# Will this change to a Trainium2 kernel pass its check?

The kernel runs 3 model parts in a row (bitnet, griffin, tinyllama) on the 8 cores of one Trainium2 chip. It is written with Tile and Bass and kept as a source tree under src/, which a build step joins into one file. The check builds it, runs it in the instruction-level simulator with the race detector on, and compares the outputs with a reference. The source before the change passes.

## The change

~~~diff
--- a/src/common/stream.py
+++ b/src/common/stream.py
@@ -18,8 +18,8 @@
         self.gate = Line(f.tc, "gate")
         self.turn = 0
         self.fine = False
-    def issue(self, s, loads, after=None, engine=None, share=WIDE):
-        engine = engine or self.f.nc.sync
+    def issue(self, s, loads, after=None, engine=None, share=WIDE, depth=None):
+        engine, flying = engine or self.f.nc.sync, []
         if after and loads:
             engine.wait_ge(after[0].sem, after[1])
         for tensor, parts in loads:
@@ -28,7 +28,10 @@
             if line.at:
                 engine.wait_ge(line.sem, line.at)
             for out, src in (piece for part in parts for piece in self.pieces(*part, share)):
-                line.up(engine.dma_start(out=out, in_=src), 16)
+                if depth and len(flying) == depth:
+                    earlier, count = flying.pop(0)
+                    engine.wait_ge(earlier.sem, count)
+                flying.append((line, line.up(engine.dma_start(out=out, in_=src), 16)))
             s.finish(line, line.at, tensor)
     def pieces(self, out, src, share):
         if not self.fine or len(out.shape) != 3 or out.shape[0] < 64:
@@ -38,10 +41,10 @@
         cuts = max(1, row // share) if count == rows else 1
         spans, width = [slice(rows * k // count, rows * (k + 1) // count) for k in range(count)], out.shape[2] // cuts
         return [(out[:, span, width * c : width * (c + 1)], src[:, span, width * c : width * (c + 1)]) for span in spans for c in range(cuts)]
-    def load(self, name, loads, engine=None, behind=(), share=WIDE):
+    def load(self, name, loads, engine=None, behind=(), share=WIDE, depth=None):
         with section(self.f, name) as s:
             if behind:
                 sp = self.f.nc.sync
                 s.finish(self.gate, self.gate.up(sp.keepalive_nop([sp.lower_ap(t[:]) for t in behind])), *behind)
-            self.issue(s, loads, engine=engine, share=share)
+            self.issue(s, loads, engine=engine, share=share, depth=depth)
 
--- a/src/griffin/gate_up.py
+++ b/src/griffin/gate_up.py
@@ -11,19 +11,19 @@
         for h in (0, 1):
             for j in (0, 1):
                 bank_of(f, g, w, h, j, 0)
-            normed = norm(f, g, s, h)
-            s.finish(f.pe, f.pe.at, (g.zG0, g.zG1)[h][0])
+            s.finish(f.pe, f.pe.up(bank_of(f, g, w, 1, 0, 1)) if h else f.pe.at + 1, (g.zG0, g.zG1)[h][0])
+        ready = f.pe.at
+        normed = [norm(f, g, s, h) for h in (1, 0)][-1]
         load(f, CURVES)
         f.nc.vector.wait_ge(f.act.sem, normed)
         for h, j in ((1, 0), (1, 1), (0, 0)):
-            finish(f, g, w, s, h, j)
+            finish(f, g, w, s, h, j, ready if (h, j) == (1, 0) else f.pe.up(bank_of(f, g, w, h, j, 1)))
         s.finish(f.pe, f.pe.at, f.banks[BANKS[0][1]])
 def last(f, g, w):
     with section(f, "griffin_gate_last") as s:
-        finish(f, g, w, s, 0, 1)
+        finish(f, g, w, s, 0, 1, f.pe.up(bank_of(f, g, w, 0, 1, 1)))
         load(f, LOGS)
-def finish(f, g, w, s, h, j):
-    ready = f.pe.up(bank_of(f, g, w, h, j, 1))
+def finish(f, g, w, s, h, j, ready):
     leave(f, g, s, h, j, ready)
     s.finish(f.pe, ready, (g.zG0, g.zG1)[h][1], w.wmg0, w.wmu0, w.wmg1, w.wmu1)
 def bank_of(f, g, w, h, j, far):
--- a/src/schedule.py
+++ b/src/schedule.py
@@ -82,7 +82,7 @@
         down.parts(f, b, w)
         shares(wire, (b.sum0, down.sources(b, 0)), (b.sum1, down.sources(b, 1)))
         late = griffin_loads.gate_r(f, gw) + griffin_loads.gate_i(f, gw) + griffin_loads.out(f, gw) + griffin_hidden[2:]
-        f.stream.load("griffin_weights", late + griffin_loads.down(f, gw), behind=[b.sum1], share=THIN)
+        f.stream.load("griffin_weights", late + griffin_loads.down(f, gw), behind=[b.sum1], share=HALF, depth=3)
         down.sums(f, b, g)
         halves(wire, (g.xG0, g.xG1), (g.z0, g.z1), "s0 h0 s1 s2 h1", squares=(g.statsx, g.row))
     down.keep_rest(f, b)
@@ -118,7 +118,7 @@
         griffin_mix_out.squares(f, g, 1)
         halves(wire, (g.zG0, g.zG1), (g.zz0, g.zz1), "s0 h0 s1 s2 h1", squares=(g.statsz, g.row))
     keys, values = tiny_loads.past(f, e)
-    f.stream.load("behind_z1", [keys] + tiny_loads.queries(f, tw), behind=g.zG0)
+    f.stream.load("keys_queries", [keys] + tiny_loads.queries(f, tw), share=HALF, depth=3)
     warm.wait(f, "z1", 2)
     back, rows = f.place("bitnet_back", hand_back.PLAN), hand_back.landing(f)
     own, last = f.place("griffin_back", griffin_back.PLAN), griffin_back.landing(f)
~~~

## Review

The change touches the stream's issue function, the order in griffin gate_up, and two loads in schedule.py. What does src/common/stream.py hold before the change, and which semaphore does each transfer raise?

~~~text
$ cat -n src/common/stream.py | sed -n '1,60p'
1	from concourse import bass
2	from src.common.lines import Line, section
3	RING = 8
4	WIDE = 16384
5	HALF = 8192
6	THIN = 4096
7	def near_far(f, t, src, view, cols=slice(None), out=slice(None)):
8	    half, parts = src.shape[0] // 2, []
9	    for other in (False, True):
10	        rows = src[bass.ds(f.ids.die(f.nc.sync, other) * half, half), cols]
11	        n = t.shape[1] // 2
12	        parts.append((t[:, n * other : n * (other + 1), out], view(rows)))
13	    return (t, parts)
14	class Stream:
15	    def __init__(self, f):
16	        self.f = f
17	        self.ring = [Line(f.tc, f"load{i}") for i in range(RING)]
18	        self.gate = Line(f.tc, "gate")
19	        self.turn = 0
20	        self.fine = False
21	    def issue(self, s, loads, after=None, engine=None, share=WIDE):
22	        engine = engine or self.f.nc.sync
23	        if after and loads:
24	            engine.wait_ge(after[0].sem, after[1])
25	        for tensor, parts in loads:
26	            line = self.ring[self.turn % RING]
27	            self.turn += 1
28	            if line.at:
29	                engine.wait_ge(line.sem, line.at)
30	            for out, src in (piece for part in parts for piece in self.pieces(*part, share)):
31	                line.up(engine.dma_start(out=out, in_=src), 16)
32	            s.finish(line, line.at, tensor)
33	    def pieces(self, out, src, share):
34	        if not self.fine or len(out.shape) != 3 or out.shape[0] < 64:
35	            return [(out, src)]
36	        rows, row = out.shape[1], out.shape[0] // 16 * out.shape[2] * 2
37	        count = min(rows, max(1, round(rows * row / share)))
38	        cuts = max(1, row // share) if count == rows else 1
39	        spans, width = [slice(rows * k // count, rows * (k + 1) // count) for k in range(count)], out.shape[2] // cuts
40	        return [(out[:, span, width * c : width * (c + 1)], src[:, span, width * c : width * (c + 1)]) for span in spans for c in range(cuts)]
41	    def load(self, name, loads, engine=None, behind=(), share=WIDE):
42	        with section(self.f, name) as s:
43	            if behind:
44	                sp = self.f.nc.sync
45	                s.finish(self.gate, self.gate.up(sp.keepalive_nop([sp.lower_ap(t[:]) for t in behind])), *behind)
46	            self.issue(s, loads, engine=engine, share=share)
~~~

The old issue raises one ring line by 16 per piece at line 31 and waits at line 29 for the line's full count, so the new wait on an earlier piece's count may be met by a later piece of the same line. What do Line.up, section and finish do in src/common/lines.py?

~~~text
$ cat -n src/common/lines.py | sed -n '1,80p'
1	from contextlib import contextmanager
2	class Line:
3	    def __init__(self, tc, name):
4	        self.sem, self.at = tc.alloc_semaphore(name), 0
5	    def up(self, inst, by=1):
6	        inst.then_inc(self.sem, by)
7	        self.at += by
8	        return self.at
9	class Section:
10	    def __init__(self):
11	        self.done = {}
12	    def finish(self, line, value, *tensors):
13	        self.done.setdefault((line.sem, value), []).extend(t[:] for t in tensors)
14	@contextmanager
15	def section(f, name):
16	    lines = f.engines + f.stream.ring + [f.stream.gate]
17	    for line in lines:
18	        line.at = 0
19	    s = Section()
20	    with f.tc.tile_critical(name=name, done=s.done):
21	        yield s
22	        for line in lines:
23	            if line.at:
24	                s.done.setdefault((line.sem, line.at), [])
~~~

The stream file showed that a ring line is reused after eight tensors and is waited on only in full. What does the schedule place ahead of the two changed loads?

~~~text
$ cat -n src/schedule.py | sed -n '1,80p'
1	from src.bitnet import attend, down, gate_up, hand_back, lift, mix_out
2	from src.bitnet import loads as bitnet_loads
3	from src.bitnet.config import HALF as TOKENS_HALF
4	from src.bitnet.config import SOURCES
5	from src.bitnet.config import SPEC as BITNET_SPEC
6	from src.bitnet.plan import BACK, FRONT, WEIGHTS
7	from src.common import consts, tables, vectors, warm
8	from src.common.exchange import Piece, Share, gather, row
9	from src.common.frame import ORDERED
10	from src.common.stream import HALF, THIN
11	from src.griffin import branches, gates, prepare
12	from src.griffin import down as griffin_down
13	from src.griffin import gate_up as griffin_gate_up
14	from src.griffin import hand_back as griffin_back
15	from src.griffin import loads as griffin_loads
16	from src.griffin import mix_out as griffin_mix_out
17	from src.griffin.config import SPEC as GRIFFIN_SPEC
18	from src.griffin.plan import PLAN as GRIFFIN
19	from src.griffin.plan import WEIGHTS as GRIFFIN_WEIGHTS
20	from src.tinyllama import attend as tiny_attend
21	from src.tinyllama import loads as tiny_loads
22	from src.tinyllama import mix_out as tiny_mix_out
23	from src.tinyllama import prepare as tiny_prepare
24	from src.tinyllama import qkv, residual
25	from src.tinyllama.config import SPEC as TINYLLAMA_SPEC
26	from src.tinyllama.config import TOKENS as LAST
27	from src.tinyllama.plan import EARLY, LATE
28	from src.tinyllama.plan import WEIGHTS as TINYLLAMA_WEIGHTS
29	SPECS = {**BITNET_SPEC, **GRIFFIN_SPEC, **TINYLLAMA_SPEC}
30	STAGGERED = ((1, 0), (1, 1), (2, 0), (1, 2), (2, 1), (1, 3), (2, 2), (2, 3))
31	def run(f):
32	    m, b, w = f.place("front", FRONT), f.place("back", BACK), f.place("bitnet_w", WEIGHTS)
33	    g, gw = f.place("griffin", GRIFFIN), f.place("griffin_w", GRIFFIN_WEIGHTS)
34	    e, t, tw = f.place("early", EARLY), f.place("late", LATE), f.place("tinyllama_w", TINYLLAMA_WEIGHTS)
35	    f.vectors = f.place("vector", vectors.PLAN)
36	    with f.tc.manual_schedule(engines=ORDERED):
37	        bitnet(f, m, b, w, g, gw, e)
38	        tinyllama(f, e, t, tw, g, *griffin(f, b, w, g, gw, e, t, tw))
39	def bitnet(f, m, b, w, g, gw, e):
40	    hidden, lower = bitnet_loads.gate_weights(f, w), bitnet_loads.down_weights(f, w)
41	    griffin_hidden = griffin_loads.hidden(f, gw)
42	    f.stream.load("bitnet_tokens", bitnet_loads.tokens(f, m), engine=f.nc.scalar)
43	    f.stream.load("bitnet_first", [vectors.first_load(f)])
44	    f.ids.read(f.nc.sync)
45	    tables.load_alone(f, tables.LOGS)
46	    f.stream.load("bitnet_tables", bitnet_loads.tables(f, m), engine=f.nc.scalar)
47	    consts.make(f)
48	    tiny_prepare.mask(f, e)
49	    lift.clear(f, m)
50	    down.clear_repeats(f, w)
51	    f.ids.read(f.nc.vector)
52	    f.stream.load("bitnet_heads", bitnet_loads.heads(f, w))
53	    vectors.turn(f, True)
54	    lift.run(f, m, w)
55	    f.stream.fine = True
56	    heads = [Piece(m.mixG0, m.mix0[:]), Piece(m.mixG1, m.mix1[:]), shared_head(m)]
57	    with gather(f, spreads=[m.mixG0, m.mixG1, m.mixG2, b.zG0, b.zG1, b.zG2, (b.stats, b.stats)], hops=4, spares=[m.spare[:]], local=[m.kvG]) as wire:
58	        large, small = bitnet_loads.out_weights(f, w), bitnet_loads.own_columns(f, m) + vectors.rest_loads(f, 2)
59	        attend.first(f, m, w, [small[0], large[0], *small[1:3], large[1], small[3]])
60	        f.stream.load("bitnet_gate", hidden, share=HALF)
61	        f.stream.load("bitnet_lower", lower, share=THIN)
62	        spare = (f.consts.zero[:16, :8], m.spare)
63	        wire.hops([Piece((m.kvG, m.kvG), m.kv[:], place=lambda t, r, far: t[:], senders=SOURCES, spare=spare, local=True)], [(1, 0)])
64	        attend.step(f, m, w)
65	        wire.hops(heads[:1], [(1, 0), (2, 0)])
66	        attend.last_two(f, m)
67	        wire.hops(heads[1:], [(1, 0), (1, 1), (2, 0), (2, 1)])
68	        f.ids.read(f.nc.tensor)
69	        mix_out.early(f, m, w, 0)
70	        lift.turn_own(f, m)
71	        vectors.turn(f, False)
72	        prepare.taps(f, g)
73	        warm.wait(f, "mix1", 3)
74	        mix_out.early(f, m, w, 1)
75	        warm.wait(f, "mix2", 2)
76	        mix_out.last(f, m, b, w)
77	        exchange(wire, (b.zG0, b.zG1, b.zG2), (b.z0, b.z1, b.z2), squares=(b.stats, b.row))
78	    f.stream.load("behind_z", griffin_loads.branches(f, gw) + griffin_hidden[:2], behind=b.zG2[:1])
79	    warm.wait(f, "z", 8)
80	    with gather(f, spreads=[g.xG0, g.xG1, (g.statsx, g.statsx)], shares=[b.sum0, b.sum1], hops=2) as wire:
~~~

The stream file showed that behind issues a keepalive nop on the sync engine and finishes the named tiles by the gate line. What stands from line 80 of the schedule on?

~~~text
$ cat -n src/schedule.py | sed -n '80,159p'
80	    with gather(f, spreads=[g.xG0, g.xG1, (g.statsx, g.statsx)], shares=[b.sum0, b.sum1], hops=2) as wire:
81	        gate_up.run(f, b, w)
82	        down.parts(f, b, w)
83	        shares(wire, (b.sum0, down.sources(b, 0)), (b.sum1, down.sources(b, 1)))
84	        late = griffin_loads.gate_r(f, gw) + griffin_loads.gate_i(f, gw) + griffin_loads.out(f, gw) + griffin_hidden[2:]
85	        f.stream.load("griffin_weights", late + griffin_loads.down(f, gw), behind=[b.sum1], share=THIN)
86	        down.sums(f, b, g)
87	        halves(wire, (g.xG0, g.xG1), (g.z0, g.z1), "s0 h0 s1 s2 h1", squares=(g.statsx, g.row))
88	    down.keep_rest(f, b)
89	    prepare.run(f, g)
90	def shared_head(m):
91	    half = lambda x, r: x[..., TOKENS_HALF * (r % 2) : TOKENS_HALF * (r % 2 + 1)]
92	    return Piece(m.mixG2, m.mix2[:], place=lambda t, r, far: half(t[:, r % 4 // 2], r), part=half)
93	def exchange(wire, landings, sources, squares, small=False, **more):
94	    pieces = [Piece(landing, source[:], small=small) for landing, source in zip(landings, sources)]
95	    order = [(1, i) for i in range(len(pieces) + 1)] + [(2, i) for i in range(len(pieces)) if not small]
96	    wire.hops(pieces + [row(*squares)], order, **more)
97	def halves(wire, landings, sources, order, squares=None):
98	    pieces = [Piece(landing, source[:]) for landing, source in zip(landings, sources)] + ([row(*squares)] if squares else [])
99	    wire.hops(pieces, [("sh".index(step[0]) + 1, int(step[1])) for step in order.split()])
100	def shares(wire, *sums):
101	    order = [(die, i) for i in range(len(sums)) for die in (0, 1)]
102	    wire.hops([Share(*one) for one in sums], order)
103	def griffin(f, b, bw, g, w, e, t, tw):
104	    with gather(f, spreads=[g.uG0, g.uG1]) as wire:
105	        branches.run(f, g, w)
106	        halves(wire, (g.uG0, g.uG1), (g.u0, g.u1), "s0 h0 s1 h1")
107	        warm.wait(f, "u", 3, bank=2)
108	    with gather(f, spreads=[g.mG0, g.mG1, g.zG0, g.zG1, (g.statsz, g.statsz)], hops=2) as wire:
109	        gates.run(f, g, w)
110	        halves(wire, (g.mG0, g.mG1), (g.m0, g.m1), "s0 h0 s1 h1")
111	        f.ids.read(f.nc.scalar)
112	        down.rest_parts(f, b, bw, range(4), (5, 6, 1, 2))
113	        griffin_mix_out.run(f, g, w, b.y, 0)
114	        down.rest_parts(f, b, bw, range(4, 7), (7, 4, 5))
115	        griffin_mix_out.squares(f, g, 0)
116	        griffin_mix_out.run(f, g, w, b.y, 1)
117	        down.rest_parts(f, b, bw, range(7, 8), (6,))
118	        griffin_mix_out.squares(f, g, 1)
119	        halves(wire, (g.zG0, g.zG1), (g.zz0, g.zz1), "s0 h0 s1 s2 h1", squares=(g.statsz, g.row))
120	    keys, values = tiny_loads.past(f, e)
121	    f.stream.load("behind_z1", [keys] + tiny_loads.queries(f, tw), behind=g.zG0)
122	    warm.wait(f, "z1", 2)
123	    back, rows = f.place("bitnet_back", hand_back.PLAN), hand_back.landing(f)
124	    own, last = f.place("griffin_back", griffin_back.PLAN), griffin_back.landing(f)
125	    with gather(f, spreads=[t.xG, (e.stats, e.stats)], shares=[g.sum1, g.sum0, b.sum2], home=[rows[:], last[128:, :]], hops=5) as wire:
126	        shares(wire, (b.sum2, down.sources(b, 2)))
127	        griffin_gate_up.run(f, g, w)
128	        griffin_down.parts(f, g, w, 1)
129	        shares(wire, (g.sum1, griffin_down.sources(g, 1)))
130	        f.stream.load("behind_sum1", tiny_loads.keys_values(f, tw) + [values], behind=[g.sum1], share=HALF)
131	        griffin_gate_up.last(f, g, w)
132	        tiny_prepare.rotation(f, t)
133	        griffin_down.parts(f, g, w, 0)
134	        shares(wire, (g.sum0, griffin_down.sources(g, 0)))
135	        down.rest_sums(f, b)
136	        griffin_down.second(f, g, e)
137	        exchange(wire, (t.xG,), (e.z,), squares=(e.stats, e.row), small=True, settle=True)
138	        hand_back.turn(f, b, back)
139	        griffin_back.turn(f, g, own, 1)
140	        home = [(lambda r: hand_back.own_place(rows, r), back.own[:]), (lambda r: hand_back.shared_place(rows, r), back.shared[:])]
141	        home += [(lambda r: griffin_back.place(last, 1, r), own.own1[:])]
142	        wire.hops((), (), home=home, filled=[rows[:], last[128:, :]])
143	    residual.turn(f, g, e)
144	    tiny_prepare.turn_keys(f, e, range(12), (7, 0, 1, 7, 0, 1, 6, 5, 7, 6, 5, 7))
145	    return own, rows, last
146	def tinyllama(f, e, t, w, g, own, rows, last):
147	    t = t.__class__({**vars(t), **vars(e)})
148	    f.stream.load("behind_x3", tiny_loads.out(f, w), behind=t.xG)
149	    with gather(f, spreads=[t.mixG], home=[t.yG[:LAST], last[:128, :]], hops=3) as wire:
150	        qkv.run(f, t, w)
151	        hand_back.store(f, rows)
152	        griffin_back.store(f, last, 1)
153	        tiny_attend.weights(f, t)
154	        tiny_attend.values(f, t)
155	        wire.hops([Piece(t.mixG, t.mix[:], small=True)], [(1, 0)])
156	        griffin_down.first(f, g)
157	        griffin_back.turn(f, g, own, 0)
158	        wire.hops((), (), home=[(lambda r: griffin_back.place(last, 0, r), own.own0[:])], filled=[last[:128, :]])
159	        griffin_back.store(f, last, 0)
~~~

Line.up returns the running count, and section resets every engine and ring line. The changed keys load lies between the z1 gather and the back gather, at line 121. Hazards named: an in-flight count met by other pieces, memory of keys and queries under a live tile once the gate is gone, and PSUM banks or normed counts in gate_up. What does the old gate_up order?

~~~text
$ cat -n src/griffin/gate_up.py | sed -n '1,80p'
1	from concourse import mybir
2	from src.common.lines import section
3	from src.common.norm import inverse_root, spread
4	from src.common.tables import CURVES, LOGS, load
5	from src.griffin.config import WIDTH
6	from src.griffin.feed import feed, pair, side_by_side, twice
7	ACT, OP = mybir.ActivationFunctionType, mybir.AluOpType
8	BANKS, NORM = ((4, 5), (6, 7)), (0, 3)
9	def run(f, g, w):
10	    with section(f, "griffin_gate") as s:
11	        for h in (0, 1):
12	            for j in (0, 1):
13	                bank_of(f, g, w, h, j, 0)
14	            normed = norm(f, g, s, h)
15	            s.finish(f.pe, f.pe.at, (g.zG0, g.zG1)[h][0])
16	        load(f, CURVES)
17	        f.nc.vector.wait_ge(f.act.sem, normed)
18	        for h, j in ((1, 0), (1, 1), (0, 0)):
19	            finish(f, g, w, s, h, j)
20	        s.finish(f.pe, f.pe.at, f.banks[BANKS[0][1]])
21	def last(f, g, w):
22	    with section(f, "griffin_gate_last") as s:
23	        finish(f, g, w, s, 0, 1)
24	        load(f, LOGS)
25	def finish(f, g, w, s, h, j):
26	    ready = f.pe.up(bank_of(f, g, w, h, j, 1))
27	    leave(f, g, s, h, j, ready)
28	    s.finish(f.pe, ready, (g.zG0, g.zG1)[h][1], w.wmg0, w.wmu0, w.wmg1, w.wmu1)
29	def bank_of(f, g, w, h, j, far):
30	    bank = f.banks[BANKS[h][j]]
31	    for i, weights in enumerate(((w.wmg0, w.wmg1), (w.wmu0, w.wmu1))):
32	        outputs = [(bank[:, 256 * i + 128 * k : 256 * i + 128 * (k + 1)], 2 * j + k, i == k == 0) for k in (0, 1)]
33	        inst = feed(f, outputs, weights, (g.zG0, g.zG1)[h], far, first=not far, last=bool(far))
34	    return inst
35	def norm(f, g, s, h):
36	    bank, rbc = f.banks[NORM[h]], (g.rbc0, g.rbc1)[h]
37	    summed = spread(f, bank[:, :128], g.statsz, 128 * h)
38	    f.nc.scalar.wait_ge(f.pe.sem, summed)
39	    normed = inverse_root(f, rbc[:], bank[:, :128], WIDTH)
40	    s.finish(f.pe, summed, g.statsz, f.consts.ones32)
41	    s.finish(f.act, normed, bank, f.consts.eps)
42	    return normed
43	def leave(f, g, s, h, j, ready):
44	    nc, bank, rbc = f.nc, f.banks[BANKS[h][j]], (g.rbc0, g.rbc1)[h]
45	    t, gel, v = ((g.t0, g.gel0, g.v0), (g.t1, g.gel1, g.v1))[j]
46	    out = ((g.hid00, g.hid01), (g.hid10, g.hid11))[h][j]
47	    nc.vector.wait_ge(f.pe.sem, ready)
48	    at = f.dve.up(nc.vector.tensor_tensor(out=t[:], in0=pair(bank), in1=twice(rbc), op=OP.mult))
49	    nc.scalar.wait_ge(f.dve.sem, at)
50	    n = f.act.up(nc.scalar.activation(out=gel[:], in_=t[:], func=ACT.Gelu_apprx_tanh))
51	    at = f.dve.up(nc.vector.tensor_tensor(out=v[:], in0=pair(bank, 256), in1=twice(rbc), op=OP.mult))
52	    nc.vector.wait_ge(f.dve.sem, at)
53	    nc.vector.wait_ge(f.act.sem, n)
54	    at = f.dve.up(nc.vector.tensor_tensor(out=out[:], in0=gel[:], in1=v[:], op=OP.mult))
55	    s.finish(f.act, n, t)
56	    s.finish(f.dve, at, out, t, gel, v, rbc, bank)
~~~

The gate_up lines showed that bank_of sets f.pe counts only by up at line 26, so f.pe.at + 1 at h = 0 in the new code names the count raised by the h = 1 up. Which pages of docs speak of a SemaphoreRace, of waits that several transfers can meet, or of a count raised by more than one transfer?

~~~text
$ grep -rnE 'SemaphoreRace|semaphore race|intermediate (value|count)|partial (value|count|wait)|same semaphore|completion semaphore' docs
(library or docs, not printed)
~~~

The search pointed to line 152 of the DMA page under docs/trainium-docs/engines, on two transfers in flight that share one semaphore. What is the rule there, and does the detector report it?

~~~text
$ cat -n docs/trainium-docs/engines/05-dma-engines.md | sed -n '138,185p'
(library or docs, not printed)
~~~

The DMA page says at line 152 that two transfers in flight on one semaphore let a count of 16(k+1) be met before transfer k has landed. It did not say whether the simulator reports it. The next deciding fact is how many pieces one tensor of the changed loads becomes. What tensors and parts do past and queries of the tinyllama loads hand to the changed keys load?

~~~text
$ cat -n src/tinyllama/loads.py | sed -n '1,50p'
1	from concourse import bass
2	from src.common.stream import near_far
3	def past(f, t):
4	    return [(x, [(x[:], f.ins[f"tinyllama_{n}_past"][:, 0].rearrange("b (p j) e -> p b (j e)", j=5))]) for n, x in (("k", t.k), ("v", t.runs))]
5	def keys_values(f, w):
6	    parts = []
7	    for i, name in enumerate(("tinyllama_w_k", "tinyllama_w_v")):
8	        parts += near_far(f, w.wkv, f.ins[name], chunks, out=slice(64 * i, 64 * i + 64))[1]
9	    return [(w.wkv, parts)]
10	def queries(f, w):
11	    src, loads = f.ins["tinyllama_w_q"], []
12	    for other, t in enumerate((w.wq0, w.wq1)):
13	        rows = src[bass.ds(f.ids.die(f.nc.sync, bool(other)) * 1024, 1024), :]
14	        loads.append((t, [(t[:], chunks(rows))]))
15	    return loads
16	def chunks(rows):
17	    return rows.rearrange("(k p) c -> p k c", p=128)
18	def out(f, w):
19	    return [near_far(f, w.wo, f.ins["tinyllama_w_o"], chunks)]
~~~

near_far hands two parts per tensor, both on one ring line, and queries hands two [128, 8, 512] views, wq0 and wq1, each of which line 36 to 38 of the stream cuts into eight row pieces at HALF on one line, as fine is set at schedule line 55. The 4th DMA then waits for 16 with three pieces in flight. Where is the tinyllama k tile, now that no gate on zG0 holds the load back?

~~~text
$ cat -n src/tinyllama/plan.py | sed -n '1,45p'
1	from src.common.arena import F32, landing
2	EARLY = {
3	    "stats": ("fix", 5408, [8, 48], F32),
4	    "row": ("last", 19648, [1, 48], F32),
5	    "z": ("fix", 5792, [128, 2, 48]),
6	    "mask": ("fix", 5984, [128, 2, 24]),
7	    "sq": ("last", 19456, [128, 2, 48]),
8	    "k": ("deep", 0, [128, 24, 320]),
9	    "runs": ("deep", 15360, [128, 24, 320]),
10	    "v": ("stem", 0, [128, 5, 24, 64]),
11	    "kT": ("tail", 0, [128, 12, 640]),
12	    "x": ("front", 14176, [64, 256]),
13	}
14	LATE = {
15	    **landing("xG", "stem", 20480, [128, 4, 2, 48]),
16	    **landing("mixG", "front", 1536, [128, 4, 4, 24]),
17	    "mixT": ("front", 8992, [128, 2, 4, 4, 24]),
18	    "yG": ("front", 3072, [64, 8, 256]),
19	    "rbc": ("front", 7168, [128, 24], F32),
20	    "qn": ("front", 7264, [128, 4, 24]),
21	    "kvn": ("front", 7456, [128, 24]),
22	    "q": ("front", 7520, [128, 6, 96]),
23	    "k2": ("front", 8672, [128, 24]),
24	    "v2": ("front", 8736, [24, 2, 64]),
25	    "p0": ("front", 8992, [128, 664]),
26	    "p1": ("front", 10336, [128, 664]),
27	    "pT": ("front", 11680, [128, 5, 192]),
28	    "pTn": ("front", 13600, [24, 192]),
29	    "mix": ("front", 13984, [128, 4, 24]),
30	    "y": ("front", 14688, [64, 256]),
31	    "part": ("front", 15200, [128, 8], F32),
32	    "peak": ("front", 15232, [128, 2], F32),
33	    "rot": ("front", 15360, [128, 128]),
34	    "inv": ("front", 15616, [128, 192], F32),
35	}
36	WEIGHTS = {
37	    "wq0": ("last", 0, [128, 8, 512]),
38	    "wq1": ("last", 8192, [128, 8, 512]),
39	    "wkv": ("deep", 30720, [128, 16, 128]),
40	    "wo": ("front", 24576, [128, 16, 256]),
41	}
~~~

k is cut into round(24 * 5120 / 8192) = 15 pieces on one line. Where do the griffin zG, rbc, statsz, sum and weight tiles lie, and does any share bytes with k, wq0 or wq1?

~~~text
$ cat -n src/griffin/plan.py | sed -n '1,65p'
1	from src.common.arena import F32, landing
2	PLAN = {
3	    "diag": ("fix", 3200, [128, 2, 4, 128]),
4	    "soft": ("fix", 5248, [128, 2], F32),
5	    "half_r": ("fix", 5280, [128, 2], F32),
6	    "half_i": ("fix", 5312, [128, 2], F32),
7	    "bsum": ("fix", 5344, [128, 2], F32),
8	    "tmp": ("fix", 5376, [128, 2], F32),
9	    "statsx": ("fix", 1280, [8, 256], F32),
10	    "statsz": ("last", 16384, [8, 256], F32),
11	    "row": ("last", 18432, [1, 256], F32),
12	}
13	for _h in (0, 1):
14	    PLAN.update({
15	        f"m{_h}": ("work", 512 * _h, [128, 2, 128]),
16	        f"zz{_h}": ("work", 1024 + 512 * _h, [128, 2, 128]),
17	        f"sq{_h}": ("work", 3840 + 512 * _h, [128, 2, 128]),
18	        f"z{_h}": ("work", 4864 + 512 * _h, [128, 2, 128]),
19	        f"yy{_h}": ("work", 4864 + 512 * _h, [128, 2, 128]),
20	        f"rbc{_h}": ("work", 5888 + 512 * _h, [128, 128], F32),
21	        f"p{_h}": ("deep", 15360 + 544 * _h, [128, 2, 131]),
22	        f"u{_h}": ("deep", 16448 + 512 * _h, [128, 2, 128]),
23	        f"side{_h}": ("deep", 17472 + 512 * _h, [128, 2, 128]),
24	        f"x1{_h}": ("work", 11840 + 1024 * _h, [128, 2, 128], F32),
25	        f"branch{_h}": ("deep", 18496 + 1024 * _h, [128, 2, 128], F32),
26	        f"keep{_h}": ("deep", 18496 + 1024 * _h, [128, 2, 128], F32),
27	        f"rest{_h}": ("deep", 20544 + 1024 * _h, [128, 2, 128], F32),
28	        f"open{_h}": ("deep", 22592 + 1024 * _h, [128, 2, 128], F32),
29	        f"feed{_h}": ("wide", 16384 + 1024 * _h, [128, 2, 128], F32),
30	        f"trail{_h}": ("wide", 18432 + 1024 * _h, [128, 2, 128], F32),
31	        **landing(f"xG{_h}", "pair", 4096 * _h, [128, 4, 2, 128]),
32	        **landing(f"uG{_h}", "pair", 8192 + 4096 * _h, [128, 4, 2, 128]),
33	        **landing(f"mG{_h}", "wide", 4096 * _h, [128, 4, 2, 128]),
34	        **landing(f"zG{_h}", "pair", 4096 * _h, [128, 4, 2, 128]),
35	    })
36	    PLAN[f"sum{_h}"] = ("wide", 4096 * _h, [128, 8, 256])
37	    for _j in range(4):
38	        PLAN[f"part{_h}{_j}"] = ("pair", 4096 + 8192 * _h + 1024 * _j, [128, 2, 256])
39	    for _i, _n in enumerate(("t", "gel", "v")):
40	        PLAN[f"{_n}{_h}"] = ("tail", 15360 + 1024 * (3 * _h + _i), [128, 2, 128], F32)
41	    for _j in (0, 1):
42	        PLAN[f"hid{_h}{_j}"] = ("work", (3072, 0, 2048, 2560)[2 * _h + _j], [128, 2, 128])
43	WEIGHTS = {
44	    "wu": ("last", 0, 2, 256),
45	    "wy": ("last", 8192, 2, 256),
46	    "wr": ("stem", 19968, 2, 256),
47	    "wi": ("stem", 0, 2, 256),
48	    "wo": ("stem", 8192, 2, 256),
49	    "wmg": ("front", 0, 2, 512),
50	    "wmu": ("front", 16384, 2, 512),
51	}
52	WEIGHTS = {f"{n}{j}": (zone, at + 16 * cols * j, [128, 8, cols]) for n, (zone, at, count, cols) in WEIGHTS.items() for j in range(count)}
53	for _k in range(4):
54	    WEIGHTS[f"wmd{_k}"] = ("side", 4096 * _k, [128, 2048])
~~~

The plans put k at deep 0 to 15360, griffin p0 at deep 15360 and above, zG0 and zG1 in pair, so wq0, wq1 and k share no bytes with zG0, zG1, rbc or statsz. Two facts remain for gate_up: which counts on f.pe and f.act norm raises, and which lines of common hold spread and inverse_root?

~~~text
$ grep -rnE '\.up\(|wait_ge|def ' src/common/norm.py
3:def inverse_root(f, out, total, width):
6:        nc.scalar.wait_ge(f.act.sem, f.act.at)
7:    at = f.act.up(nc.scalar.activation(out=out, in_=total, func=ACT.Ln, bias=f.consts.eps[:n], scale=1.0 / width))
8:    nc.scalar.wait_ge(f.act.sem, at)
9:    return f.act.up(nc.scalar.activation(out=out, in_=out, func=ACT.Exp, scale=-0.5))
10:def squares_row(f, s, groups, row, width, bank, used, at=0):
14:            counts.append(f.act.up(nc.scalar.activation(out=sq, in_=x, func=ACT.Square)))
17:            nc.tensor.wait_ge(f.act.sem, counts.pop(0))
20:    n = f.pe.up(inst)
21:    nc.scalar.wait_ge(f.pe.sem, n)
22:    copied = f.act.up(nc.scalar.copy(out=row[:1, at : at + width], in_=bank[:1, :width]))
25:def spread(f, out, stats, at):
26:    return f.pe.up(f.nc.tensor.matmul(out, lhsT=f.consts.ones32[:], rhs=stats[:, at : at + out.shape[1]], start=True, stop=True))
~~~

norm.py shows act and pe rise in engine order, with spread raising f.pe once. That the detector reports a wait below the full count is likely, not seen. The question for this check is whether the wait for 16 with three pieces in flight on one ring line is reported, or whether the kernel passes.

## Verdict

1. The change adds waits between DMAs of one load, drops the zG0 gate from the keys load and moves gate_up matmuls ahead of the norms.
2. Before, stream.py line 29 waited for a ring line's full count, with nothing later in flight on it.
3. With depth=3 the fourth piece waits for the first piece's count. near_far (lines 9 to 13) hands both parts of a tensor together, and issue (lines 25 to 31) puts them on one line. With fine set at schedule line 55, k ([128, 24, 320]) becomes round(24 * 5120 / 8192) = 15 pieces on one line. Its first wait is for 16 while three pieces, up to 48, are in flight. The DMA page, line 152, says a later transfer's engines can fill that count. This is the heaviest risk: the wait can be met by different increments.
4. Memory: k is at deep 0, wq0 and wq1 at last 0 and 8192, statsz at last 16384, zG in pair. They share no bytes.
5. gate_up: at h = 0, f.pe.at + 1 is count 1, which bank_of(1, 0, 1) raises after the zG0 near matmuls on the tensor engine. normed is the later h = 0 count, so it covers both norms. Banks 4 to 7 keep their pe waits.
6. Open: the DMA page did not say whether the simulator reports such a wait, and arrival order of zG1 far was not read. Likely result: a semaphore race at the new wait.

Forecast: semaphore race.

## The check

~~~text
tile_stack_bitnet_griffin_tinyllama.py: 45 modules, 1918 lines
E   concourse.bass_interp.WorkerRaceCondition: Worker process crashed during simulation: 1 (exit code 1), 3 (exit code 1), 4 (exit code 1), 6 (exit code 1), 7 (exit code 1)
E   Worker 1 raised bass_rust.SemaphoreRace: SP (I-38768) waits for semaphore $105 load0 >= 256, which can be met by SP (I-9724) (incremented it to 256) and also by SP (I-9726) (incremented it to 288): on hardware the wait may pass after either.
E   (The other workers' errors are in this exception's `raised`, and on stderr.)
1 failed
~~~

## Finding the cause

The race detector reports the sync engine's wait on load0 as one that two increments can meet, at 256 and at 288. Do the other crashed workers name the same wait, and does check.log tie it to a source line or to a load?

~~~text
$ grep -rnE 'SemaphoreRace|RaceCondition|waits for semaphore|stream\.py' check.log
29:bass_rust.SemaphoreRace: SP (I-38768) waits for semaphore $105 load0 >= 256, which can be met by SP (I-9724) (incremented it to 256) and also by SP (I-9726) (incremented it to 288): on hardware the wait may pass after either.
43:bass_rust.SemaphoreRace: SP (I-38768) waits for semaphore $105 load0 >= 256, which can be met by SP (I-9724) (incremented it to 256) and also by SP (I-9726) (incremented it to 288): on hardware the wait may pass after either.
57:bass_rust.SemaphoreRace: SP (I-38768) waits for semaphore $105 load0 >= 256, which can be met by SP (I-9724) (incremented it to 256) and also by SP (I-9726) (incremented it to 288): on hardware the wait may pass after either.
71:bass_rust.SemaphoreRace: SP (I-38768) waits for semaphore $105 load0 >= 256, which can be met by SP (I-9724) (incremented it to 256) and also by SP (I-9726) (incremented it to 288): on hardware the wait may pass after either.
85:bass_rust.SemaphoreRace: SP (I-38768) waits for semaphore $105 load0 >= 256, which can be met by SP (I-9724) (incremented it to 256) and also by SP (I-9726) (incremented it to 288): on hardware the wait may pass after either.
99:E   concourse.bass_interp.WorkerRaceCondition: Worker process crashed during simulation: 1 (exit code 1), 3 (exit code 1), 4 (exit code 1), 6 (exit code 1), 7 (exit code 1)
100:E   Worker 1 raised bass_rust.SemaphoreRace: SP (I-38768) waits for semaphore $105 load0 >= 256, which can be met by SP (I-9724) (incremented it to 256) and also by SP (I-9726) (incremented it to 288): on hardware the wait may pass after either.
~~~

Which other code reads the ring, its turn or the result of issue, so that giving each paced piece its own ring line could disturb it?

~~~text
$ grep -rnE '\.issue\(|\.ring|\.turn\b|RING|stream\.load\(|depth=' src
src/schedule.py:42:    f.stream.load("bitnet_tokens", bitnet_loads.tokens(f, m), engine=f.nc.scalar)
src/schedule.py:43:    f.stream.load("bitnet_first", [vectors.first_load(f)])
src/schedule.py:46:    f.stream.load("bitnet_tables", bitnet_loads.tables(f, m), engine=f.nc.scalar)
src/schedule.py:52:    f.stream.load("bitnet_heads", bitnet_loads.heads(f, w))
src/schedule.py:53:    vectors.turn(f, True)
src/schedule.py:60:        f.stream.load("bitnet_gate", hidden, share=HALF)
src/schedule.py:61:        f.stream.load("bitnet_lower", lower, share=THIN)
src/schedule.py:71:        vectors.turn(f, False)
src/schedule.py:78:    f.stream.load("behind_z", griffin_loads.branches(f, gw) + griffin_hidden[:2], behind=b.zG2[:1])
src/schedule.py:85:        f.stream.load("griffin_weights", late + griffin_loads.down(f, gw), behind=[b.sum1], share=HALF, depth=3)
src/schedule.py:121:    f.stream.load("keys_queries", [keys] + tiny_loads.queries(f, tw), share=HALF, depth=3)
src/schedule.py:130:        f.stream.load("behind_sum1", tiny_loads.keys_values(f, tw) + [values], behind=[g.sum1], share=HALF)
src/schedule.py:138:        hand_back.turn(f, b, back)
src/schedule.py:139:        griffin_back.turn(f, g, own, 1)
src/schedule.py:143:    residual.turn(f, g, e)
src/schedule.py:148:    f.stream.load("behind_x3", tiny_loads.out(f, w), behind=t.xG)
src/schedule.py:157:        griffin_back.turn(f, g, own, 0)
src/common/lines.py:16:    lines = f.engines + f.stream.ring + [f.stream.gate]
src/common/stream.py:3:RING = 8
src/common/stream.py:17:        self.ring = [Line(f.tc, f"load{i}") for i in range(RING)]
src/common/stream.py:19:        self.turn = 0
src/common/stream.py:21:    def issue(self, s, loads, after=None, engine=None, share=WIDE, depth=None):
src/common/stream.py:26:            line = self.ring[self.turn % RING]
src/common/stream.py:27:            self.turn += 1
src/common/stream.py:44:    def load(self, name, loads, engine=None, behind=(), share=WIDE, depth=None):
src/common/stream.py:49:            self.issue(s, loads, engine=engine, share=share, depth=depth)
src/bitnet/attend.py:83:        f.stream.issue(s, rides, share=HALF)
~~~

What does the changed issue function look like in src/common/stream.py now, line by line?

~~~text
$ cat -n src/common/stream.py | sed -n '14,50p'
14	class Stream:
15	    def __init__(self, f):
16	        self.f = f
17	        self.ring = [Line(f.tc, f"load{i}") for i in range(RING)]
18	        self.gate = Line(f.tc, "gate")
19	        self.turn = 0
20	        self.fine = False
21	    def issue(self, s, loads, after=None, engine=None, share=WIDE, depth=None):
22	        engine, flying = engine or self.f.nc.sync, []
23	        if after and loads:
24	            engine.wait_ge(after[0].sem, after[1])
25	        for tensor, parts in loads:
26	            line = self.ring[self.turn % RING]
27	            self.turn += 1
28	            if line.at:
29	                engine.wait_ge(line.sem, line.at)
30	            for out, src in (piece for part in parts for piece in self.pieces(*part, share)):
31	                if depth and len(flying) == depth:
32	                    earlier, count = flying.pop(0)
33	                    engine.wait_ge(earlier.sem, count)
34	                flying.append((line, line.up(engine.dma_start(out=out, in_=src), 16)))
35	            s.finish(line, line.at, tensor)
36	    def pieces(self, out, src, share):
37	        if not self.fine or len(out.shape) != 3 or out.shape[0] < 64:
38	            return [(out, src)]
39	        rows, row = out.shape[1], out.shape[0] // 16 * out.shape[2] * 2
40	        count = min(rows, max(1, round(rows * row / share)))
41	        cuts = max(1, row // share) if count == rows else 1
42	        spans, width = [slice(rows * k // count, rows * (k + 1) // count) for k in range(count)], out.shape[2] // cuts
43	        return [(out[:, span, width * c : width * (c + 1)], src[:, span, width * c : width * (c + 1)]) for span in spans for c in range(cuts)]
44	    def load(self, name, loads, engine=None, behind=(), share=WIDE, depth=None):
45	        with section(self.f, name) as s:
46	            if behind:
47	                sp = self.f.nc.sync
48	                s.finish(self.gate, self.gate.up(sp.keepalive_nop([sp.lower_ap(t[:]) for t in behind])), *behind)
49	            self.issue(s, loads, engine=engine, share=share, depth=depth)
~~~

The changed issue puts all pieces of a tensor on one ring line at lines 26 to 34, and the log names the same wait six times. Apart from schedule.py, attend.py line 83 calls issue, without depth, and so keeps its path. The question for this run is whether one ring line per paced piece makes each wait unambiguous and lets the kernel pass.

The message names the sync engine's wait on load0 for 256, which I-9724 meets by raising it to 256 and I-9726 can meet as well by raising it to 288. In stream.py lines 26 to 34 a tensor takes one ring line, and each piece adds 16 to it. With depth=3, set by the change in schedule.py lines 85 and 121, three pieces of one tensor can be in flight on one semaphore when lines 31 to 33 wait for the oldest one's count. A DMA finishes on up to 16 engines independently, so increments of a later piece can fill that count. Before the change the waits in issue asked for the full count of a line, with nothing later in flight on it.

~~~diff
--- a/src/common/stream.py
+++ b/src/common/stream.py
@@ -23,16 +23,20 @@
         if after and loads:
             engine.wait_ge(after[0].sem, after[1])
         for tensor, parts in loads:
-            line = self.ring[self.turn % RING]
-            self.turn += 1
-            if line.at:
-                engine.wait_ge(line.sem, line.at)
+            line, ends = None, {}
             for out, src in (piece for part in parts for piece in self.pieces(*part, share)):
                 if depth and len(flying) == depth:
                     earlier, count = flying.pop(0)
                     engine.wait_ge(earlier.sem, count)
-                flying.append((line, line.up(engine.dma_start(out=out, in_=src), 16)))
-            s.finish(line, line.at, tensor)
+                if depth or line is None:
+                    line = self.ring[self.turn % RING]
+                    self.turn += 1
+                    if line.at:
+                        engine.wait_ge(line.sem, line.at)
+                ends[line] = line.up(engine.dma_start(out=out, in_=src), 16)
+                flying.append((line, ends[line]))
+            for line, count in ends.items():
+                s.finish(line, count, tensor)
     def pieces(self, out, src, share):
         if not self.fine or len(out.shape) != 3 or out.shape[0] < 64:
             return [(out, src)]
~~~

The kernel likely passes. Each paced piece has its own line, and a line is used again after eight pieces, when the depth of three has already made the sync engine wait for its earlier piece. The tensors list the last count of each line that they used, so readers wait for all pieces. Loads without depth keep one line per tensor.

~~~text
tile_stack_bitnet_griffin_tinyllama.py: 45 modules, 1922 lines
Relative error of output 0 in the simulator: 6.164e-03
Relative error of output 1 in the simulator: 7.808e-03
Relative error of output 2 in the simulator: 7.855e-03
1 passed
~~~

The fix was run again with one part left out at a time (lines of the changed kernel):
- src/common/stream.py:26: needed; without it: E   NameError: name 'ends' is not defined
- src/common/stream.py:34: needed; without it: E   AttributeError: 'NoneType' object has no attribute 'up'

## Why

In src/common/stream.py the changed issue put all pieces of a tensor on one ring line, each adding 16. With depth=3 it issued three pieces and then waited for the oldest one's count, while later pieces of the same tensor could still be in flight on that semaphore. The run raised SemaphoreRace: the SP wait for load0 >= 256 could be met by I-9724, which raised it to 256, or by I-9726, which raised it to 288. The message does not say which of the two loads with depth=3 held that wait. Letting each paced piece take the next ring line, with depth=3 and the other changes kept, passed.

In these versions, issue's waits on ring lines held where no DMA had been issued on the line past the awaited count, and one failed where later pieces already had been.

Read before the verdict: src/common/stream.py:1-60, src/common/lines.py:1-80, src/schedule.py:1-80, src/schedule.py:80-159, src/griffin/gate_up.py:1-80, docs/trainium-docs/engines/05-dma-engines.md:138-185, src/tinyllama/loads.py:1-50, src/tinyllama/plan.py:1-45, src/griffin/plan.py:1-65.
